# Will this change to a Trainium2 kernel pass its check?

The kernel runs 4 model parts in a row (falcon, t5enc, olmo, t5dec) on the 8 cores of one Trainium2 chip. It is written with Tile and Bass and kept as a source tree under src/, which a build step joins into one file. The check builds it, runs it in the instruction-level simulator with the race detector on, and compares the outputs with a reference. The source before the change passes.

## The change

~~~diff
--- a/src/common/handover.py
+++ b/src/common/handover.py
@@ -1,5 +1,4 @@
 from src.common.arena import BANKS, in_bytes
-from src.common.base import BF16, P
 from src.common.plan import PASSED
 class Rows:
     def __init__(self, tiles, per, width):
@@ -17,13 +16,6 @@
             mine = layer.mine(sync, out.shape[2])
             src = tile_.rearrange("p (g n) -> p g n", g=per)[:, :, mine]
             layer.stream.plain(out[:, per * n : per * n + per, :], src)
-    def keep(self, layer):
-        self.dram = layer.nc.dram_tensor(layer.name + "_x", [P * len(self), self.width], BF16)
-        for i in range(len(self)):
-            layer.stream.plain(self.dram[i * P : (i + 1) * P, :], self[i])
-    def own_rows(self, layer, out, n):
-        rows = self.dram.rearrange("(i r) d -> r i d", i=len(self))[layer.mine(layer.nc.sync, n), :, :]
-        layer.stream.plain(out, rows.rearrange("t i (b c) -> (t b) i c", b=P // n))
 class Step:
     def __init__(self, name, act, mbytes=0.0):
         self.name, self.act, self.mbytes = name, act, mbytes
--- a/src/olmo/attention.py
+++ b/src/olmo/attention.py
@@ -1,7 +1,7 @@
 from src.common.base import ALU, BF16, F32, P, cut_in, flat
 from src.common.exchange import BY_RANK, ROWS
 from src.common.norms import rsqrt_on_act, square_sum, sum_over_cores
-from src.common.psum import accumulate, add_turned, affine, turned
+from src.common.psum import accumulate, affine, turned
 from src.common.softmax import add_mask, exponents as exp_rows, row_max as max_rows
 from src.olmo.config import CW, D, E, EPS, H, KT, SM_SCALE
 def rope_tables(s, i, nm, g):
@@ -15,16 +15,8 @@
     v.tensor_tensor(out=sh[:, :, 0, :], in0=gh[:, :, 0, :], in1=sn, op=ALU.mult)
     minus = s.nsn[:, i, :].unsqueeze(1).to_broadcast([P, 2, 64])
     v.tensor_tensor(out=sh[:, :, 1, :], in0=gh[:, :, 1, :], in1=minus, op=ALU.mult)
-def channels(k):
-    h, j = divmod(k, 8)
-    return slice(1024 * h + j, 1024 * (h + 1), 8)
-def transpose_x(s, i, banks):
-    for q in range(4):
-        ps = s.bank(banks[q % len(banks)], [P, 4, P], F32, "xt")
-        add_turned(s.nc, ps, [s.x[i][:, channels(4 * q + j)] for j in range(4)], s.const.ident[:], True, True)
-        affine(s.nc, "act" if q % 2 else "dve", s.xT[:, 4 * q : 4 * q + 4, i * P : (i + 1) * P], ps[:])
 def project(s, ps, m, i, ks=range(KT)):
-    pairs = [(s.xT[:, k, i * P : (i + 1) * P], s.w[m][k]) for k in ks]
+    pairs = [(s.x[i][:, k, :], s.w[m][k]) for k in ks]
     accumulate(s.nc, ps[:], pairs, start=ks[0] == 0, stop=ks[-1] == KT - 1)
 def sum_squares(s, ps, i, j):
     square_sum(s.nc, s.tile("junk", [P, CW])[:], ps[:], s.stat[:, 2 * i + j : 2 * i + j + 1])
--- a/src/olmo/kernel.py
+++ b/src/olmo/kernel.py
@@ -4,9 +4,9 @@
 from src.common.psum import affine
 from src.olmo.attention import (
     exponents, heads_T, mix_heads, normalize, open_scores, probs_T, project, qk_scales, rope_tables, rotate, row_max,
-    scale_keys, scale_queries, scores, send_statistics, sum_squares, transpose_x,
+    scale_keys, scale_queries, scores, send_statistics, sum_squares,
 )
-from src.olmo.config import CW, KT, NT, T, TOK
+from src.olmo.config import CW, KT, NT, T
 from src.olmo.ffn import down, down_late_last, finish_hidden, gate_up, gate_up_open
 from src.olmo.final import (
     fold, norm_and_add, rows_for_all, rows_for_rank0, square_rows, store_rows_for_all, sum_partials,
@@ -17,28 +17,26 @@
     DEPTH, State, down_loads, early_steps, gate_up_loads, landings, load_pool_library, load_wo, make_late_constants,
     tiles,
 )
-from src.t5enc.plan import spare_landings
+from src.t5enc.plan import own_rows as own_rows_before, spare_landings
 def make(program, before):
     s = State(program)
     take(s, before, "o")
     return s, early_steps(s, before)
 def queries_keys_values(s, before, tail):
     take_over(s, before, "g", (EARLY_HEAP, *HEAPS))
-    tiles(s, before.rows, spare_landings(before))
+    tiles(s, before.turned, spare_landings(before))
     s.ex.open(sets(tail.sets), landings(s, tail.landings))
+    for i in range(NT):
+        s.ex.broadcast("own", s.xown[:, i, :], own_rows_before(before, i), group="own", rearrange="R (S t) c -> S (t R) c")
+    s.ex.arrive("own")
     load_pool_library(s)
     s.nc.scalar.preload_act_table_set("natural_log_exp_and_others")
     affine(s.nc, "act", s.nsn[:], s.sn, -1.0)
-    transpose_x(s, 0, (4, 5, 6, 7))
     q = [s.bank(0, [P, CW], F32, "q0")]
-    s.keep_warm(2, 2)
-    project(s, q[0], "w_q", 0, range(0, 8))
-    transpose_x(s, 1, (4, 5, 6, 7))
+    project(s, q[0], "w_q", 0)
     v = s.vps = [s.bank(4 + i, [P, CW], F32, f"v{i}") for i in range(NT)]
     load_wo(s)
     s.stream.load(gate_up_loads(s, 2), depth=DEPTH)
-    s.x.keep(s)
-    project(s, q[0], "w_q", 0, range(8, KT))
     sum_squares(s, q[0], 0, 0)
     for i in range(NT):
         rope_tables(s, i, "q", s.gq)
@@ -59,6 +57,7 @@
     s.stream.load(gate_up_loads(s, 3), depth=DEPTH)
     tail("W2")
     project(s, v[0], "w_v", 0, range(0, 4))
+    s.ex.settle("own")
     send_statistics(s, 6, "ssq")
     project(s, v[0], "w_v", 0, range(4, KT))
     s.nc.scalar.copy(s.v[0][:], v[0][:])
@@ -133,7 +132,6 @@
     s.stream.load(gate_up_loads(s, 4) + down_loads(s, (0, 1, 3)), after=s.sent, depth=DEPTH)
     take(s, before, "d")
     early[0].act(None)
-    s.x.own_rows(s, s.sbuf("xown", [P, NT, CW])[:], TOK)
     gate_up(s, first, range(0, 6), slice(P, T))
     gate_up_open(s, second)
     gate_up(s, second, range(0, 6))
--- a/src/olmo/oproj.py
+++ b/src/olmo/oproj.py
@@ -22,8 +22,8 @@
 def x_part(s, i, qs, banks):
     for q, b in zip(qs, banks):
         ps = s.x2ps[i, q] = s.bank(b, [P, 4, P], F32, "x2")
-        blocks = [s.x[i][:, r * CW + h : (r + 1) * CW : 2] for r in (2 * q, 2 * q + 1) for h in range(2)]
-        add_turned(s.nc, ps, blocks, s.const.ident[:], True, False)
+        x = s.x[i][:, 4 * q : 4 * q + 4, :]
+        s.nc.tensor.matmul(ps[:], s.const.ident[:], x, start=True, stop=False, skip_group_check=True)
 def y_norm(s, i):
     v = s.nc.vector
     ya = s.y_all[i]
--- a/src/olmo/plan.py
+++ b/src/olmo/plan.py
@@ -18,14 +18,15 @@
         40, y_all0=4160, y_all1=4160, part_all0=4096, y_own0=544, y_own1=544,
         ssq_all=512, part_all1_0=1024, part_all1_1=1024,
     ),
-    **in_a_row(163, xT=8192, wo=8192, qT=1024, kT=1024, v0=512, v1=512),
+    **in_a_row(171, wo=8192, qT=1024, kT=1024, v0=512, v1=512),
+    "xown": 182,
     **in_a_row(72, qr0=1024, qr1=1024, kr0=1024, kr1=1024),
 })
 EARLY_HEAP, HEAPS, LATE_HEAP = (76, 84), ((188, 192), (193.25, 194)), (24, 28)
 GU_STEPS = ("g0 u0 g1 u1", "g2 u2", "g3 u3", "g4", "u4 g5 u5 g6 u6")
 sets = lambda more: Block(
-    ["ssq", "mix0", "mix1", "y0", "y1", "part0", "part1", "part13", "rows0", *more],
-    groups=["parts", "y", "rows"],
+    ["own", "ssq", "mix0", "mix1", "y0", "y1", "part0", "part1", "part13", "rows0", *more],
+    groups=["own", "parts", "y", "rows"],
     like=dict(y0="ssq", part0="mix0", part1="mix1", rows0="ssq"),
 )
 
--- a/src/olmo/tiles.py
+++ b/src/olmo/tiles.py
@@ -32,6 +32,7 @@
     ones_where(g, fold[:, 8:], [[-1, P]], 0, 8, range(0, P * N_CORES, P))
 def tiles(s, x, mixed):
     s.x = x
+    s.sbuf("xown", [P, NT, CW])
     s.sbuf("ssq_all", [4 * N_CORES, P], F32)
     s.mix_all = [view.rearrange("p r (h t) -> p r h t", h=H) for view in mixed]
     s.y_all = s.several("y_all", NT, [P, N_CORES, YW], F32)
@@ -40,7 +41,6 @@
     s.part_all1 = s.several("part_all1_", 4, [P, 512])
     s.rows_all, s.out_all = (flat(t[:]).bitcast(BF16)[:, 0:D] for t in s.y_all)
     s.out_all = cut_in(s.out_all, N_CORES)
-    s.sbuf("xT", [P, KT, T])
     s.sbuf("stat", [P, 4], F32)
     s.sbuf("rsc", [P, 4], F32)
     s.sbuf("qT", [P, H, T])
@@ -53,7 +53,7 @@
         out=s.rsc[:, 0:1], in0=s.const.minus_half[:, 0:1], scalar1=1.0, scalar2=None, op0=ALU.mult
     )
 def landings(s, more):
-    shared = [s.ssq_all, *s.y_all, *s.y_own, s.part_all0, *s.part_all1]
+    shared = [s.xown, s.ssq_all, *s.y_all, *s.y_own, s.part_all0, *s.part_all1]
     return [t[:] for t in shared] + more
 def early_steps(s, before):
     s.w, s.wgu, s.wgu_tile, s.wd = {}, {}, {}, {}
@@ -77,11 +77,11 @@
     return loads
 def attention_weights(s, m):
     n = ("w_q", "w_k", "w_v").index(m)
-    src = s.ins[m].rearrange("(h p k) n -> h p k n", p=P, k=8)
+    src = s.ins[m].rearrange("(h r p j) n -> h p r (j n)", h=2, p=P, j=2)
     loads, s.w[m] = [], {}
     for h in range(2):
         t = s.over(f"{m}{h}", [P, 8, CW], kib=8 * n + 4 * h)
-        loads.append(Load(t[:], src[h]))
+        loads.append(Load(t[:].rearrange("p (r j) n -> p r (j n)", j=2), src[h], [t[:]]))
         s.w[m] |= {8 * h + k: t[:, k, :] for k in range(8)}
     return loads
 def load_wo(s):
--- a/src/t5enc/ffn.py
+++ b/src/t5enc/ffn.py
@@ -1,11 +1,11 @@
-from src.common.base import ACTF, ALU, P, cut_in, flat
+from src.common.base import ACTF, ALU, BF16, P, cut_in, flat
 from src.common.exchange import BY_RANK
-from src.common.psum import accumulate, add_turned, affine, product, times_row
+from src.common.psum import accumulate, add_turned, affine, product, times_row, turned
 from src.common.routes import rows_to_rank0, store_on_rank0
 from src.common.sections import gated_tiles
 from src.common.stream import cut
-from src.t5enc.config import DC, NF, NT, N_NEXT
-from src.t5enc.plan import out_view, part_view, ssq_group, xy_view
+from src.t5enc.config import DC, NF, NT
+from src.t5enc.plan import out_view, own_rows, part_view, ssq_group, xy_view
 from src.t5enc.wo import ffn_columns
 def ffn_up(e, i, j):
     nc, bank = e.nc, e.next_bank()
@@ -66,13 +66,13 @@
     add(half[:, 0:2, :], half[:, 0:2, :], half[:, 2:4, :])
     add(half[:, 0, :], half[:, 0, :], half[:, 1, :])
     add(own_rows(e, i), half[:, 0, :], e.res[i][:])
-def own_rows(e, i):
-    return e.outp[i % 2][:] if i < N_NEXT else out_view(e, i)[:, 0, :]
 def send_out(e, i):
-    if i < N_NEXT:
-        e.ex.gather(("out", i), out_view(e, i), own_rows(e, i), **BY_RANK)
-    else:
-        rows_to_rank0(e.ex, ("out", i), own_rows(e, i), lambda r: out_view(e, i)[:, r, :])
+    rows_to_rank0(e.ex, ("out", i), own_rows(e, i), lambda r: out_view(e, i)[:, r, :])
+def send_turned(e, i):
+    view = cut_in(e.next_bank()[:].bitcast(BF16)[:, 0 : 2 * P], 2)
+    blocks = [own_rows(e, i)[:, j:DC:2] for j in range(2)]
+    turned(e.nc, view, blocks, e.const.ident[:], cut_in(e.xtp[i][:], 2), "act")
+    e.ex.gather(("xt", i), xy_view(e, i), e.xtp[i][:], **BY_RANK)
 def store_out(e, i):
     store_on_rank0(e, cut(e.out[i * P : (i + 1) * P, :], flat(out_view(e, i)), 1024))
 
--- a/src/t5enc/kernel.py
+++ b/src/t5enc/kernel.py
@@ -6,10 +6,10 @@
 from src.common.sections import Relay
 from src.t5enc.attention import attend, mix, normalize, scores, softmax, transpose_p
 from src.t5enc.config import KT_D, NF, NT
-from src.t5enc.ffn import combine, down, ffn_unit, ffn_up, send_out, send_partials, store_out
+from src.t5enc.ffn import combine, down, ffn_unit, ffn_up, send_out, send_partials, send_turned, store_out
 from src.t5enc.plan import (
     ATTENTION, FEED_FORWARD, FREE_BANK, HAND_OVER, HAND_OVER_BANKS, O_BANK, PT_BANKS, SCORE_BANKS, SETS, START,
-    START_BANKS, TAIL_SETS, in_blocks, landings,
+    START_BANKS, TAIL_SETS, landings, tail_landings,
 )
 from src.t5enc.project import first_k, project_qk, project_v, row_broadcast, row_stats, scale_qk, transpose_x
 from src.t5enc.tiles import (
@@ -55,7 +55,7 @@
 class Tail:
     sets = TAIL_SETS
     def __init__(self, e):
-        self.e, self.steps, self.landings = e, feed_forward_steps(e), in_blocks(e)
+        self.e, self.steps, self.landings = e, feed_forward_steps(e), tail_landings(e)
     def __call__(self, script, *banks):
         self.e.use_banks(banks)
         run_script(script, self.steps)
@@ -130,6 +130,7 @@
         "T": lambda i: send_partials(e, i),
         "C": lambda i: combine(e, i),
         "R": lambda i: send_out(e, i),
+        "B": lambda i: send_turned(e, i),
         "W": lambda i: store_out(e, i),
     }
 
--- a/src/t5enc/plan.py
+++ b/src/t5enc/plan.py
@@ -13,7 +13,7 @@
     block=100, block2=120, block3=132, scratch=139, w_u=163, bias=183, v=201.875,
     **in_a_row(
         183, gu0=512, gu1=512, gu2=512, gl0=256, gl1=256, gl2=256, rb2_0=512, rb2_1=512,
-        outp0=512, outp1=512, sst0=512, sst1=512, res0=512, res1=512,
+        xtp0=512, xtp1=512, sst0=512, sst1=512, res0=512, res1=512,
     ),
 ))
 BLOCK, BLOCK2, BLOCK3, SCRATCH = 20 * 1024, 12 * 1024, 7 * 1024, 24 * 1024
@@ -45,9 +45,11 @@
 START_BANKS = (5, 6, 7, 0, 1, 2, 3, 4)
 PT_BANKS, O_BANK, FREE_BANK, SCORE_BANKS = (0, 1), 2, 3, (4, 6)
 HAND_OVER_BANKS = (4, 5, 6, 7, 3)
-KINDS = dict(mix=NT, xy=NT, part=3, out=2, ssq=len(SSQ_GROUPS))
+KINDS = dict(mix=NT, xy=NT, part=3, out=2, xt=N_NEXT, ssq=len(SSQ_GROUPS))
 SETS = Block([(kind, i) for kind, n in KINDS.items() for i in range(n)])
 TAIL_SETS = [(kind, i) for kind in ("part", "out") for i in range(KINDS[kind], NT)]
+def tail_landings(e):
+    return [e.block("part", 0), e.block2("part", 2), e.xyraw[:, 0, 0:16]]
 def landings(e):
     return in_blocks(e) + [t[:] for t in (e.mix01, *e.xy, *e.ssq)]
 def in_blocks(e):
@@ -63,7 +65,9 @@
 def xy_view(e, i):
     return cut_in(e.xy[i][:], 8)
 def out_view(e, i):
-    return xy_view(e, i) if i < N_NEXT else part_view(e, i - 2)
+    return (e.block("part", 0), e.block2("part", 2))[i] if i < N_NEXT else part_view(e, i - 2)
+def own_rows(e, i):
+    return out_view(e, i)[:, 0, :]
 def ssq_group(i):
     return next(n for n, group in enumerate(SSQ_GROUPS) if i in group)
 def ssq_view(e, i):
@@ -82,6 +86,6 @@
     A8 M3 A9 N4 P10 P11 X1 M4 A10 A11 F0 N5 O2 O3 M5
 """
 FEED_FORWARD = """
-    F1 X2 F2 F3 X3 O4 O5 X4 F4 X5 G1 Z0 Z1 Z2 Z5 D0 T0 G2 C0 R0 Z3 D1 T1 G3 C1 R1 Z6 W0 D2 T2 G4 W1 Z7 Z4 G5
+    F1 X2 F2 F3 X3 O4 O5 X4 F4 X5 G1 Z0 Z1 Z2 Z5 D0 T0 G2 C0 R0 Z3 D1 T1 B0 G3 C1 R1 Z6 W0 D2 T2 B1 G4 W1 Z7 Z4 G5
 """
 
--- a/src/t5enc/tiles.py
+++ b/src/t5enc/tiles.py
@@ -1,7 +1,7 @@
 from concourse import bass
 from src.common.arena import Region, Turns, in_bytes
-from src.common.base import F32, P
-from src.common.handover import Rows, load_step
+from src.common.base import F32, P, cut_in
+from src.common.handover import load_step
 from src.common.layer import Layer
 from src.common.norms import in_runs
 from src.common.softmax import exponents
@@ -52,11 +52,11 @@
     e.nmax, e.rinv = t("nmax", [P, 2 * 2 * NT], F32), t("rinv", [P, NT, HEADS], F32)
 def landing_tiles(e):
     e.xy = e.several("xy", NT, [P, 16 * P])
-    e.rows = Rows([t[:] for t in e.xy[:N_NEXT]], 1, D)
+    e.turned = [cut_in(t[:], KT_D) for t in e.xy[:N_NEXT]]
     e.ssq = [e.tile(f"ssq_in{n}", [P, 8 * 32 * len(group)]) for n, group in enumerate(SSQ_GROUPS)]
 def ffn_tiles(e):
     e.gu, e.gl, e.rb2 = e.several("gu", 3, [P, 2 * P]), e.several("gl", 3, [P, P]), e.several("rb2_", 2, [P, P], F32)
-    e.hid, e.outp = e.several("hid", NT, [P, NF * P]), e.several("outp", 2, [P, DC])
+    e.hid, e.xtp = e.several("hid", NT, [P, NF * P]), e.several("xtp", N_NEXT, [P, 2 * P])
     e.sst = e.several("sst", 2, [P, 8 * 32])
 def constants(e):
     nc = e.nc
~~~

## Review

The diff moves tiles in src/t5enc/plan.py: out0 and out1 go to block views, xtp replaces outp, and a set kind xt appears. What do the placements, SETS, TAIL_SETS, in_blocks and the view functions in that file say about which bytes each landing shares?

~~~text
$ cat -n src/t5enc/plan.py | sed -n '1,80p'
1	from src.common.arena import in_a_row, places, slots
2	from src.common.base import BF16, F32, P, cut_in
3	from src.common.exchange import Block
4	from src.t5enc.config import DC, KT_D, NT, N_NEXT, N_PB, N_PT, N_SN, SSQ_GROUPS, T
5	EARLY_HEAP, HEAP = (31, 32), (194, 201.875)
6	PLACES = places(dict(
7	    w_k=0, w_q=8, w_v=16, qt=28,
8	    w_d0=0, w_d1=16,
9	    xy=32,
10	    w_o=56, w_g=64, kt=84, xres=87, **in_a_row(90, mixq0=512, mixq1=512, mixt0=512, mixt1=512),
11	    mix01=92, hid=92,
12	    **in_a_row(92, res2=512, res3=512, res4=512, res5=512),
13	    block=100, block2=120, block3=132, scratch=139, w_u=163, bias=183, v=201.875,
14	    **in_a_row(
15	        183, gu0=512, gu1=512, gu2=512, gl0=256, gl1=256, gl2=256, rb2_0=512, rb2_1=512,
16	        outp0=512, outp1=512, sst0=512, sst1=512, res0=512, res1=512,
17	    ),
18	))
19	BLOCK, BLOCK2, BLOCK3, SCRATCH = 20 * 1024, 12 * 1024, 7 * 1024, 24 * 1024
20	IN_BLOCK = dict(
21	    mix=(slots(0, NT - 2, 4096), [8, 2 * P], BF16),
22	    xt=((0,), [KT_D // 2, T], BF16),
23	    pout=(slots(0, 2, 4096), [8, DC], BF16),
24	    half=((8192,), [4, DC], F32),
25	    part=((12288, 16384), [8, DC], BF16),
26	    rb=((12288,), [T], F32),
27	    xs=((16384,), [NT, DC], BF16),
28	)
29	IN_BLOCK2 = dict(
30	    xt=((0,), [KT_D // 2, T], BF16),
31	    part=(slots(0, 3, 4096), [8, DC], BF16),
32	)
33	IN_BLOCK3 = dict(
34	    part=((0,), [8, DC], BF16),
35	    xyraw=((4096,), [2, T], BF16),
36	)
37	_PB = N_SN * T * 4
38	_PT = _PB + N_PB * T * 2
39	IN_SCRATCH = dict(
40	    sn=(slots(0, N_SN, T * 4), [T], F32),
41	    pb=(slots(_PB, N_PB, T * 2), [NT, P], BF16),
42	    pt=(slots(_PT, N_PT, T * 2), [NT, P], BF16),
43	    junk=((_PT,), [8 * DC], BF16),
44	)
45	START_BANKS = (5, 6, 7, 0, 1, 2, 3, 4)
46	PT_BANKS, O_BANK, FREE_BANK, SCORE_BANKS = (0, 1), 2, 3, (4, 6)
47	HAND_OVER_BANKS = (4, 5, 6, 7, 3)
48	KINDS = dict(mix=NT, xy=NT, part=3, out=2, ssq=len(SSQ_GROUPS))
49	SETS = Block([(kind, i) for kind, n in KINDS.items() for i in range(n)])
50	TAIL_SETS = [(kind, i) for kind in ("part", "out") for i in range(KINDS[kind], NT)]
51	def landings(e):
52	    return in_blocks(e) + [t[:] for t in (e.mix01, *e.xy, *e.ssq)]
53	def in_blocks(e):
54	    return [e.xs[:, NT - 1, DC - 16 :], e.xt[1][:, 0, 0:16], e.xyraw[:, 0, 0:16]]
55	def part_view(e, i):
56	    if i in (0, NT - 1):
57	        return e.block("part", 1 if i == 0 else 0)
58	    return e.block2("part", i - 1) if i < 4 else e.block3("part")
59	def mix_view(e, i):
60	    return e.block("mix", i - 2) if i > 1 else e.mix01[:, i, :].rearrange("p (r f) -> p r f", r=8)
61	def spare_landings(e):
62	    return [e.block("part", 0), e.block2("part", 0)]
63	def xy_view(e, i):
64	    return cut_in(e.xy[i][:], 8)
65	def out_view(e, i):
66	    return xy_view(e, i) if i < N_NEXT else part_view(e, i - 2)
67	def ssq_group(i):
68	    return next(n for n, group in enumerate(SSQ_GROUPS) if i in group)
69	def ssq_view(e, i):
70	    n = ssq_group(i)
71	    view = e.ssq[n][:].rearrange("p (r k c) -> p r k c", r=8, c=32)
72	    return view[:, :, SSQ_GROUPS[n].index(i), :]
73	START = """
74	    T0 U0 B1 T1 U1 B1 K0 T2 R0 K1 E R1 U2 E T3 K2 R2 E U3 T4 K3 R3 U4 E T5 K4 R4 K5 E U5
75	    R5 E Q0 V0
76	"""
77	ATTENTION = """
78	    L0 S0 Q2 S1 Q1 P0 V5 S2 V1 P1 V4 S3 V3 P2 S4 V2 L1 P3 S5 A0 Q3 A1 N0 P4 M0 A2 P5 S6 Q4 S7 A3 N1
79	    Q5 P6 M1 S8 A4 Y0 P7 Y3 A5 S9 N2 O0 P8 A6 X0 S10 H1 A7 M2 N3 P9 S11 O1
80	"""
~~~

In the diff out_view puts out0 on block part 0, which part_view (lines 55 to 58) also gives to part 5, and out1 on block2 part 2, which part 3 and out 5 share; mix 5 lies at block 12288 too. From the Block import at line 3: how do sets, groups, open and arrive order such landings across cores?

~~~text
$ cat -n src/common/exchange.py | sed -n '1,80p'
1	from contextlib import ExitStack
2	from concourse import bass
3	from src.common.base import CORES, ENG, WHOLE_CHIP
4	from src.common.ordering import follow, note_own_send, skip_own_sends, skip_triggers
5	from src.common.routes import address, arms
6	BY_RANK = dict(repeat="R p f -> S p R f")
7	ROWS = dict(repeat="R p f -> S (R p) f")
8	SPREAD = dict(repeat="R (i j) f -> S (R i) (j f)", sizes={"i": 16, "j": 8})
9	class Block:
10	    def __init__(self, sets, groups=(), like=()):
11	        self.sets, self.groups, self.like = list(sets), list(groups), dict(like)
12	        assert len(set(self.sets)) == len(self.sets) and set(self.like) <= set(self.sets)
13	        self.slots = len(self.sets) - len(self.like) + len(self.groups)
14	class Set:
15	    def __init__(self, slot):
16	        self.slot, self.triggers = slot, []
17	        self.forget()
18	    def expect(self, count, into, ranks=range(CORES)):
19	        for rank in ranks:
20	            self.owed[rank] += count
21	            self.into[rank].append(into)
22	    def forget(self):
23	        self.owed, self.into = dict.fromkeys(range(CORES), 0), {r: [] for r in range(CORES)}
24	class Group:
25	    def __init__(self, slot):
26	        self.slot, self.due, self.sources = slot, dict.fromkeys(range(CORES), 0), {r: [] for r in range(CORES)}
27	    def note(self, rank, source, count):
28	        self.due[rank] += count
29	        self.sources[rank].append(source)
30	class Exchange:
31	    def __init__(self, tc):
32	        self.tc, self.nc, self.cc, self._open = tc, tc.nc, None, None
33	    def open(self, block, landings):
34	        assert self._open is None, "the block before is still open"
35	        self._open, landings = ExitStack(), list(landings)
36	        self.cc = self._open.enter_context(
37	            self.tc.collective(replica_groups=WHOLE_CHIP, sems=block.slots, shared_outs=landings)
38	        )
39	        free, self._sets = iter(self.cc.sems), {}
40	        for name in block.sets:
41	            shared = name in block.like
42	            self._sets[name] = Set(self._sets[block.like[name]].slot if shared else next(free))
43	        self._groups = {name: Group(next(free)) for name in block.groups}
44	    def close(self):
45	        for name in self._groups:
46	            self.settle(name)
47	        owing = [name for name, one in self._sets.items() if any(one.owed.values())]
48	        assert not owing, f"nobody awaits {owing}"
49	        self._open.close()
50	        self._open = None
51	    def broadcast(self, name, dst, src, *, group=None, **pattern):
52	        one, group = self._sets[name], group and self._groups[group]
53	        one.expect(self.cc.remote_dma_broadcast_einops(
54	            dst, src, remote_sem=one.slot, local_sem=group.slot if group else None, **pattern
55	        ), dst)
56	        one.triggers.append(self.cc.last_trigger.ins)
57	        note_own_send(self.tc, self.cc.last_trigger.ins)
58	        if group:
59	            for rank in range(CORES):
60	                group.note(rank, src, self.nc.gpsimd.remote_dma_broadcast_local_sem_inc)
61	    def arrive(self, name, into=None, hold=False):
62	        one = self._sets[name]
63	        owed, landed = set(one.owed.values()), one.into[0]
64	        assert len(owed) == 1, f"{name} brings the cores different counts: {one.owed}"
65	        one.forget()
66	        return self.cc.wait_inc(one.slot, *owed, acquire=landed if into is None else into, block_collective=hold)
67	    def arrive_on(self, rank, *names):
68	        for one in (self._sets[name] for name in names):
69	            self.cc.wait_inc(one.slot, one.owed[rank], acquire=one.into[rank])
70	    def forget(self, *names):
71	        for name in names:
72	            self._sets[name].forget()
73	    def gather(self, name, dst, src, **how):
74	        self.broadcast(name, dst, src, **how)
75	        return self.arrive(name)
76	    def skip_own(self, name, inst):
77	        skip_triggers(self.tc, inst.ins, self._sets[name].triggers)
78	    def send(self, name, moves, *, group=None, then=None, apart=False, behind=()):
79	        group, plans = group and self._groups[group], {rank: moves(rank) for rank in range(CORES)}
80	        set_of = lambda rank: self._sets[name(rank) if callable(name) else name]
~~~

Lines 36 to 38 open a collective whose shared_outs are the landings; lines 61 to 66 arrive by one wait over the summed count of a set, and lines 58 to 60 note group sources. From settle at line 46: what does it wait for?

~~~text
$ cat -n src/common/exchange.py | sed -n '78,140p'
78	    def send(self, name, moves, *, group=None, then=None, apart=False, behind=()):
79	        group, plans = group and self._groups[group], {rank: moves(rank) for rank in range(CORES)}
80	        set_of = lambda rank: self._sets[name(rank) if callable(name) else name]
81	        for rank, plan in plans.items():
82	            lanes = [engine for engines, _, _ in plan for engine in engines]
83	            assert len(set(lanes)) == len(lanes), (rank, lanes)
84	            for engines, src, to in plan:
85	                for dst_rank, landing in to:
86	                    set_of(rank).expect(len(engines), landing, [dst_rank])
87	                if group:
88	                    group.note(rank, src, len(engines))
89	        for arm, rank in arms(self.tc, [ENG.Pool]):
90	            sem, fused = set_of(rank).slot.sem, []
91	            for engines, src, to in plans[rank]:
92	                found = [(landing, *address(arm, dst_rank, engines)) for dst_rank, landing in to]
93	                into = [bass.Dst(landing, rid=rid, pnc=pnc, write_sem=sem) for landing, rid, pnc, _ in found]
94	                fused.append(bass.RemoteDMATransfer(dma_engine_mask=found[0][3], srcs=[src], dsts=into))
95	            if fused:
96	                sent = self.cc.remote_dma_fused(fused, local_sem=group.slot if group else None)
97	                if apart:
98	                    skip_own_sends(self.tc, sent.ins, "it shares no bytes with the broadcasts before it")
99	                for one in behind:
100	                    follow(self.tc, sent.ins, one.ins, "leave the DMA engines to the loads")
101	            if then:
102	                then(rank)
103	    def settle(self, name):
104	        group = self._groups[name]
105	        due, group.due = group.due, dict.fromkeys(range(CORES), 0)
106	        if not any(due.values()):
107	            return
108	        sources, group.sources = group.sources, {r: [] for r in range(CORES)}
109	        def wait(count, aps):
110	            return self.cc.wait_inc(group.slot, count, acquire_for_writing=aps, block_collective=True)
111	        if len(set(due.values())) == 1:
112	            every = []
113	            for ap in (ap for r in range(CORES) for ap in sources[r]):
114	                if not any(ap is one for one in every):
115	                    every.append(ap)
116	            return wait(due[0], every)
117	        for _, rank in arms(self.tc, [ENG.Pool]):
118	            if due[rank]:
119	                wait(due[rank], sources[rank])
~~~

The lines before showed that open passes block.slots and shared_outs to collective and leaves the meaning to the library. Where in the library are collective, shared_outs, wait_inc, block_collective and the broadcast's group handled, so that the guard on a landing can be read?

~~~text
$ grep -rnE 'shared_outs|def wait_inc|block_collective|def collective|remote_dma_broadcast_einops|last_trigger' lib/concourse
(library or docs, not printed)
~~~

Settle waits on the group count for writing to its sources (lines 103 to 119); the library grep named integration.py:7088 for collective, and open_sends.py:656 for block_collective. The hazards still open are the part 3 landing on out1's rows, mix 5 against out0's bytes, xtp reuse and xown's bytes. In src/t5enc/kernel.py, where does the tail split and the first block close?

~~~text
$ cat -n src/t5enc/kernel.py | sed -n '14,93p'
14	from src.t5enc.project import first_k, project_qk, project_v, row_broadcast, row_stats, scale_qk, transpose_x
15	from src.t5enc.tiles import (
16	    Encoder, constants, early_steps, early_tiles, ffn_tiles, landing_tiles, load_down, load_rest, tiles,
17	)
18	from src.t5enc.wo import ffn_columns, ffn_row, ffn_row_on_pool, ffn_stats, project_o, residual_t, send_xy
19	def make(program, before):
20	    e = Encoder(program)
21	    take(e, before, "up")
22	    early_tiles(e)
23	    return e, early_steps(e)
24	def attention(e, before):
25	    take_over(e, before, "down")
26	    tiles(e, before.rows)
27	    e.relay = Relay(e.tc, "ffn", ("sum", "scale", "gate", "product"))
28	    banks = e.eight_banks()
29	    e.use_banks([banks[n] for n in START_BANKS])
30	    constants(e)
31	    e.x.own_columns(e, e.xs)
32	    load_rest(e)
33	    start(e)
34	    landing_tiles(e)
35	    for ssq in e.ssq:
36	        e.nc.gpsimd.memset(ssq[:], 0.0)
37	    ones_where(e.nc.gpsimd, e.flip[:], [[1, P]], 1 - P, 1)
38	    e.ex.open(SETS, landings(e))
39	    e.pt_bank = [e.bank(n, [P, 512], name="pt") for n in PT_BANKS]
40	    e.o_bank = e.bank(O_BANK, [P, 512], name="o")
41	    e.use_banks([e.bank(FREE_BANK, [P, 512], name="free")])
42	    e.s = [e.bank(n, [P, 1024], name="s") for n in SCORE_BANKS]
43	    run_script(ATTENTION, attention_steps(e))
44	def feed_forward(e, early):
45	    e.last_matmul = None
46	    ffn_tiles(e)
47	    banks = e.eight_banks()
48	    e.pt_bank, e.o_bank = [banks[n] for n in PT_BANKS], banks[O_BANK]
49	    steps = {**attention_steps(e), **feed_forward_steps(e), "Z": lambda n: early[n].act(e.last_matmul)}
50	    e.use_banks([banks[n] for n in HAND_OVER_BANKS])
51	    run_script(HAND_OVER, steps)
52	    e.use_banks(banks)
53	    run_script(FEED_FORWARD, steps)
54	    e.ex.close()
55	class Tail:
56	    sets = TAIL_SETS
57	    def __init__(self, e):
58	        self.e, self.steps, self.landings = e, feed_forward_steps(e), in_blocks(e)
59	    def __call__(self, script, *banks):
60	        self.e.use_banks(banks)
61	        run_script(script, self.steps)
62	def start(e):
63	    evacs, first = [], []
64	    def project_k(i):
65	        if i == 0:
66	            first.extend(e.next_bank() for _ in range(2))
67	            first_k(e, first, 0, KT_D // 2)
68	        elif i == 1:
69	            first_k(e, first, KT_D // 2, KT_D)
70	            evacs.extend(lambda n=n, bank=bank: scale_qk(e, 1, n, bank) for n, bank in enumerate(first))
71	        else:
72	            evacs.append(project_qk(e, 1, i))
73	    run_script(START, {
74	        "B": lambda n: idle(e.nc, e.next_bank()[:], e.const.ident, n),
75	        "T": lambda i: transpose_x(e, i),
76	        "U": lambda i: row_stats(e, i),
77	        "R": lambda i: row_broadcast(e, e.split[:, 2 * i : 2 * i + 2], e.rb[:, i * P : (i + 1) * P]),
78	        "K": project_k,
79	        "E": lambda: evacs.pop(0)(),
80	        "Q": lambda i: project_qk(e, 0, i)(),
81	        "V": lambda b: project_v(e, b)(),
82	    })
83	def attention_steps(e):
84	    def unit(u):
85	        scores(e, u)
86	        softmax(e, u)
87	    return {
88	        "S": unit,
89	        "P": lambda u: transpose_p(e, u),
90	        "A": lambda u: attend(e, u),
91	        "N": lambda i: normalize(e, i),
92	        "M": lambda i: mix(e, i),
93	        "H": lambda i: e.ex.arrive(("mix", i), hold=True),
~~~

Line 53 runs FEED_FORWARD and line 54 closes the block; the tail steps follow under a second open from queries_keys_values. In src/olmo/kernel.py, which tail scripts, arrivals and settle points stand between the new own broadcast, which reads out0 and out1, and the send of part 3 that overwrites out1's bytes?

~~~text
$ cat -n src/olmo/kernel.py | sed -n '24,103p'
24	    return s, early_steps(s, before)
25	def queries_keys_values(s, before, tail):
26	    take_over(s, before, "g", (EARLY_HEAP, *HEAPS))
27	    tiles(s, before.rows, spare_landings(before))
28	    s.ex.open(sets(tail.sets), landings(s, tail.landings))
29	    load_pool_library(s)
30	    s.nc.scalar.preload_act_table_set("natural_log_exp_and_others")
31	    affine(s.nc, "act", s.nsn[:], s.sn, -1.0)
32	    transpose_x(s, 0, (4, 5, 6, 7))
33	    q = [s.bank(0, [P, CW], F32, "q0")]
34	    s.keep_warm(2, 2)
35	    project(s, q[0], "w_q", 0, range(0, 8))
36	    transpose_x(s, 1, (4, 5, 6, 7))
37	    v = s.vps = [s.bank(4 + i, [P, CW], F32, f"v{i}") for i in range(NT)]
38	    load_wo(s)
39	    s.stream.load(gate_up_loads(s, 2), depth=DEPTH)
40	    s.x.keep(s)
41	    project(s, q[0], "w_q", 0, range(8, KT))
42	    sum_squares(s, q[0], 0, 0)
43	    for i in range(NT):
44	        rope_tables(s, i, "q", s.gq)
45	        rope_tables(s, i, "k", s.gk)
46	    tail("C2 R2")
47	    rotate(s, q[0], "q", 0, s.qr[0])
48	    q.append(s.bank(2, [P, CW], F32, "q1"))
49	    project(s, q[1], "w_q", 1)
50	    sum_squares(s, q[1], 1, 0)
51	    rotate(s, q[1], "q", 1, s.qr[1])
52	    k = [s.bank(1, [P, CW], F32, "k0"), s.bank(3, [P, CW], F32, "k1")]
53	    project(s, k[0], "w_k", 0)
54	    sum_squares(s, k[0], 0, 1)
55	    rotate(s, k[0], "k", 0, s.kr[0])
56	    project(s, k[1], "w_k", 1)
57	    sum_squares(s, k[1], 1, 1)
58	    rotate(s, k[1], "k", 1, s.kr[1])
59	    s.stream.load(gate_up_loads(s, 3), depth=DEPTH)
60	    tail("W2")
61	    project(s, v[0], "w_v", 0, range(0, 4))
62	    send_statistics(s, 6, "ssq")
63	    project(s, v[0], "w_v", 0, range(4, KT))
64	    s.nc.scalar.copy(s.v[0][:], v[0][:])
65	    tail("D3 T3", *lent(s, 7, 6))
66	def lent(s, *banks):
67	    return [s.bank(n, [P, 512], name="tail") for n in banks]
68	def attention(s):
69	    qk_scales(s, 6)
70	    kh = [scale_keys(s, i, s.kr[i]) for i in range(NT)]
71	    qh = [scale_queries(s, i, s.qr[i]) for i in range(NT)]
72	    s.space.end_heap(*in_bytes(EARLY_HEAP)[0])
73	    open_scores(s, 0, (2, 3))
74	    project(s, s.vps[1], "w_v", 1, range(0, 5))
75	    heads_T(s, kh[0], s.kT, 0, 0, "dve")
76	    heads_T(s, qh[0], s.qT, 0, 1, "act")
77	    heads_T(s, kh[1], s.kT, 1, 4, "dve")
78	    heads_T(s, qh[1], s.qT, 1, 7, "act")
79	    scores(s, 0)
80	    open_scores(s, 1, (6, 0))
81	    scores(s, 1)
82	    row_max(s, 0, 0)
83	    row_max(s, 0, 1)
84	    exponents(s, 0, 0)
85	    exponents(s, 0, 1)
86	    row_max(s, 1, 0)
87	    project(s, s.vps[1], "w_v", 1, range(5, 11))
88	    s.keep_warm(1, 1)
89	    normalize(s, 0, 0)
90	    normalize(s, 0, 1)
91	    exponents(s, 1, 0)
92	    row_max(s, 1, 1)
93	    exponents(s, 1, 1)
94	    probs_T(s, 0, (4, 1))
95	    mix_heads(s, 0, (2, 3))
96	    project(s, s.vps[1], "w_v", 1, range(11, KT))
97	    s.nc.scalar.copy(s.v[1][:], s.vps[1][:])
98	    s.x2T = s.over("x2T", [P, KT, T], kib=0)
99	    s.keep_warm(1, 0)
100	    normalize(s, 1, 0)
101	    normalize(s, 1, 1)
102	    probs_T(s, 1, (4, 5))
103	    mix_heads(s, 1, (6, 7))
~~~

Lines 60 to 65 put send_statistics for ssq, then tail D3 T3; the change inserts settle of own before the ssq send. Does send_statistics arrive with hold, so that a core sends part 3 only after every core settled its own broadcast, or does the wait leave later sends free?

~~~text
$ cat -n src/olmo/attention.py | sed -n '18,62p'
18	def channels(k):
19	    h, j = divmod(k, 8)
20	    return slice(1024 * h + j, 1024 * (h + 1), 8)
21	def transpose_x(s, i, banks):
22	    for q in range(4):
23	        ps = s.bank(banks[q % len(banks)], [P, 4, P], F32, "xt")
24	        add_turned(s.nc, ps, [s.x[i][:, channels(4 * q + j)] for j in range(4)], s.const.ident[:], True, True)
25	        affine(s.nc, "act" if q % 2 else "dve", s.xT[:, 4 * q : 4 * q + 4, i * P : (i + 1) * P], ps[:])
26	def project(s, ps, m, i, ks=range(KT)):
27	    pairs = [(s.xT[:, k, i * P : (i + 1) * P], s.w[m][k]) for k in ks]
28	    accumulate(s.nc, ps[:], pairs, start=ks[0] == 0, stop=ks[-1] == KT - 1)
29	def sum_squares(s, ps, i, j):
30	    square_sum(s.nc, s.tile("junk", [P, CW])[:], ps[:], s.stat[:, 2 * i + j : 2 * i + j + 1])
31	def rotate(s, src, nm, i, out):
32	    v = s.nc.vector
33	    a = s.tile("rot_a", [P, CW], F32)
34	    b = s.tile("rot_b", [P, CW], F32)
35	    ca, sa = getattr(s, f"ca_{nm}{i}"), getattr(s, f"sa_{nm}{i}")
36	    v.tensor_tensor(out=a[:], in0=src[:], in1=ca[:], op=ALU.mult)
37	    ph = src[:].rearrange("p (h f e) -> p h f e", f=2, e=64)
38	    sh = sa[:].rearrange("p (h f e) -> p h f e", f=2, e=64)
39	    bh = b[:].rearrange("p (h f e) -> p h f e", f=2, e=64)
40	    for f in range(2):
41	        v.tensor_tensor(out=bh[:, :, 1 - f, :], in0=ph[:, :, f, :], in1=sh[:, :, f, :], op=ALU.mult)
42	    v.tensor_tensor(out=out[:], in0=a[:], in1=b[:], op=ALU.add)
43	def send_statistics(s, bank, name):
44	    nc = s.nc
45	    ps = s.bank(bank, [4, P], F32, "st")
46	    nc.tensor.transpose(ps[:], s.stat[:], s.const.identf[:])
47	    row = s.sbuf("statT", [4, P], F32)
48	    affine(nc, "act", row[:], ps[:])
49	    s.ex.gather(name, s.ssq_all[:], row[:], **ROWS)
50	def qk_scales(s, bank):
51	    ps = s.bank(bank, [P, 4], F32, "tot")
52	    first = sum_over_cores(s.nc, ps[:], s.ssq_all[:], s.sel4[:])
53	    rsqrt_on_act(s.nc, s.rsc[:], ps[:], D, EPS)
54	    return first
55	def scale_queries(s, i, qr):
56	    qh = s.over(f"qh{i}", [P, CW], kib=3 + i)
57	    affine(s.nc, "act", qh[:], qr[:], s.rsc[:, 2 * i : 2 * i + 1])
58	    return qh
59	def scale_keys(s, i, kr):
60	    kh = s.over(f"kh{i}", [P, CW], kib=3.5 + i)
61	    engine, scale = (s.nc.vector, s.nc.gpsimd)[i], s.rsc[:, 2 * i + 1 : 2 * i + 2]
62	    engine.tensor_scalar(out=kh[:], in0=kr[:], scalar1=scale, scalar2=SM_SCALE, op0=ALU.mult, op1=ALU.mult)
~~~

Line 49 gathers ssq, and exchange.py line 75 arrives without hold, so nothing read yet makes the part 3 send on a core wait for other cores' ssq. combine sits in src/t5enc/ffn.py, from which the diff moves own_rows to plan.py. How do send_partials and combine in that file arrive, hold or order their sends and landings?

~~~text
$ cat -n src/t5enc/ffn.py | sed -n '36,78p'
36	    if i + 1 < NT:
37	        done["product", 3] = [e.ssq[ssq_group(i + 1)], e.sst[(i + 1) % 2]]
38	    gu, gl = lambda j: e.gu[j % 3], lambda j: e.gl[j % 3]
39	    with e.relay.section(done):
40	        gated_tiles(
41	            e.relay, nc, NF, 3,
42	            products=lambda j: gate_and_up(e, banks[j], i, j),
43	            scale=lambda j: times_row(nc, cut_in(gu(j)[:], 2), cut_in(banks[j][:, 0 : 2 * P], 2), e.rb2[i % 2][:]),
44	            activate=lambda j: nc.scalar.activation(out=gl(j)[:], in_=gu(j)[:, 0:P], func=ACTF.Gelu_apprx_tanh),
45	            multiply=lambda j: nc.vector.tensor_tensor(hid_column(e, i, j), gl(j)[:], gu(j)[:, P : 2 * P], ALU.mult),
46	            beside=lambda j: ffn_columns(e, i + 1) if j == 3 and i + 1 < NT else None,
47	        )
48	def down(e, i):
49	    nc, out, bank = e.nc, flat(e.block("pout", i)), e.next_bank()
50	    residual = [e.xyraw[:, m, i * P : (i + 1) * P] for m in range(2)]
51	    add_turned(nc, cut_in(bank[:, 0:DC], 2), residual, e.const.ident[:], True, True)
52	    e.res[i] = e.tile(f"res{i}", [P, DC])
53	    affine(nc, "act", e.res[i][:], bank[:, 0:DC])
54	    for n in range(4):
55	        bank, cols = e.next_bank(), slice(512 * n, 512 * n + 512)
56	        pairs = ((hid_column(e, i, k), e.w_d[k][:, cols]) for k in range(NF))
57	        e.last_matmul = accumulate(nc, bank[:], pairs)
58	        affine(nc, "dve" if n == 3 else "act", out[:, cols], bank[:])
59	def send_partials(e, i):
60	    e.ex.broadcast(("part", i), part_view(e, i), e.block("pout", i), rearrange="R p S f -> S p R f")
61	    e.ex.arrive(("part", i))
62	def combine(e, i):
63	    part, half = part_view(e, i), e.block("half")
64	    add = lambda out, a, b: e.nc.vector.tensor_tensor(out, a, b, ALU.add)
65	    e.arrived = add(half, part[:, 0:4, :], part[:, 4:8, :])
66	    add(half[:, 0:2, :], half[:, 0:2, :], half[:, 2:4, :])
67	    add(half[:, 0, :], half[:, 0, :], half[:, 1, :])
68	    add(own_rows(e, i), half[:, 0, :], e.res[i][:])
69	def own_rows(e, i):
70	    return e.outp[i % 2][:] if i < N_NEXT else out_view(e, i)[:, 0, :]
71	def send_out(e, i):
72	    if i < N_NEXT:
73	        e.ex.gather(("out", i), out_view(e, i), own_rows(e, i), **BY_RANK)
74	    else:
75	        rows_to_rank0(e.ex, ("out", i), own_rows(e, i), lambda r: out_view(e, i)[:, r, :])
76	def store_out(e, i):
77	    store_on_rank0(e, cut(e.out[i * P : (i + 1) * P, :], flat(out_view(e, i)), 1024))
~~~

Lines 59 to 61 send part with no hold and no group, so the part 3 send is free unless a wait holds the queue. The library grep named integration.py and open_sends.py:656. What do the library lines about block_collective in integration.py say of a wait without it, for sends behind it?

~~~text
$ grep -rnE block_collective lib/concourse/kernels/custom_comms/integration.py
(nothing)
~~~

No line of integration.py names block_collective, so the wait is defined elsewhere. What do the docs say of block_collective, and of sends behind a wait without it?

~~~text
$ grep -rnE block_collective docs
(nothing)
~~~

The docs do not name block_collective either, so the stalling of a later send is unread. Which library lines outside open_sends.py:656 use block_collective, and what do they show about a wait without it?

~~~text
$ grep -rnE 'block_collective|holds? (back|up) (every|later|the)|acquire_for_writing' lib/concourse
(library or docs, not printed)
~~~

The hits point to tile.py lines 607 to 806: a wait on a block's own slot without block_collective executes nothing itself, while with the flag it executes as a Pool wait ahead of the same collective's later sends. In tile.py lines 733 to 806, does a wait without block_collective order later triggers in any other way?

~~~text
$ cat -n lib/concourse/tile.py | sed -n '733,808p'
(library or docs, not printed)
~~~

tile.py lines 745 to 749 say that by default a wait on a block's own slot executes nothing itself, and with block_collective it is a Pool wait that the same collective's later sends stay behind. The part 3 send therefore waits for no peer's ssq. Still open: the check in open_sends.py, the count of semaphore slots, and 182 KiB for xown. Does the check report a race between the own broadcast and the part 3 landing?

## Verdict

1. The change puts out1 on block2 part 2, which part_view gives to part 3 (plan.py 55-58), and out0 on block part 0, which is also part 5. After the second open, each core broadcasts its own rows from both.
2. Before, own rows lay in outp and x came from xy, so no part landing met a source still being read.
3. Reads before the open, such as W1 on rank 0, likely finish first, because tail_landings names both views. The own broadcast follows the open, so that guard does not cover it.
4. Settle (exchange.py 109-116) holds a core's ssq send until its own broadcast has read its sources. A peer can learn this from the ssq arrival.
5. send_statistics gathers without hold (attention.py 49, exchange.py 75), and tile.py 745-749 says such a wait executes nothing on Pool. T3 (kernel.py 65) sends part 3 with no hold (ffn.py 59-61). D3 (ffn.py 48-58) reads no ssq_all, and qk_scales, its reader, is traced later.
6. A fast core can thus write part 3 over a slow core's out1 rows while their broadcast still reads them. This weighs most and likely fires as a data race.
7. The change's weight order, 1024h+256r+2p+j, matches block 8h+2r+j of the gathered x, so values likely agree.
8. Unread and open: xown's bytes at 182 KiB, slot counts, mix 5 against out0, pout reuse, and a build refusal from open_sends.py.

Forecast: data race.

## The check

~~~text
tile_stack_falcon_t5_olmo_t5dec.py: 49 modules, 3450 lines
E   concourse.bass_interp.WorkerRaceCondition: Worker process crashed during simulation: 2 (exit code 1), 4 (exit code 1), 5 (exit code 1), 6 (exit code 1), 7 (exit code 1), 8 (exit code 1)
E   Worker 2 raised bass_rust.RaceCondition: Multi-core race on block2_13843: prior op issued by core 0, current op issued by core 1 (detected on core 1)
E   READ(block2_13843) without proper synchronization with prior op WRITE(block2_13843) that updates collective_2_88 to 78, but this READ only waited on collective_2_88 >= 72.
E   Prior Instruction I-18238 :  PL RemoteDMABroadcastHostgenTriggerAnt wait:S[Activation_88]>=279 out=[dt.bfloat16@block2_13843_set+4096:[[6144, 128], [1, 2048]]] in=[dt.bfloat16@block_13842_set+2048:[[10240, 128], [1, 2048]]] contiguous_bytes=512 remote_sem=119 remote_sem_name=collective_2_88 local_sem_update=SyncUpdate(sync_type='semaphore', id=168, ant_name='DMAHOSTGEN1_88', update_mode='sem-add-imm', update_value=16, update_reg=None) src_stride_d=512 src_stride_i=262144 src_stride_j=0 dst_stride_s=512 dst_stride_i=262144 dst_stride_j=0 dim_i=128 dim_j=1 dst_shared=False cce=0 cce_dtype=0 replica_group_size=8 port_peer_only=False  layer=timed_kernel
E   Current Instruction I-17649 :  PL RemoteDMABroadcastHostgenTriggerAnt out=[dt.bfloat16@xown_17623_set+256:[[512, 128], [1, 256]]] in=[dt.bfloat16@block2_13843_set+4096:[[6144, 128], [1, 256]]] contiguous_bytes=512 remote_sem=140 remote_sem_name=collective_23_88 local_sem_update=SyncUpdate(sync_type='semaphore', id=126, ant_name='collective_9_88', update_mode='sem-add-imm', update_value=16, update_reg=None) src_stride_d=4194304 src_stride_i=262144 src_stride_j=0 dst_stride_s=262144 dst_stride_i=2097152 dst_stride_j=0 dim_i=16 dim_j=1 dst_shared=False cce=0 cce_dtype=0 replica_group_size=8 port_peer_only=False  layer=timed_kernel
E   Prior WRITE AP: PhysicalAccessPattern(ap=[[6144, 128], [1, 256]], offset=4096, dtype=dt.bfloat16, dynamic_ap_info=None, memref='block2_13843', memsetref='block2_13843_set', shape_register=None, bass_ap=None)
E   Current READ AP: PhysicalAccessPattern(ap=[[6144, 16], [1, 256]], offset=4096, dtype=dt.bfloat16, dynamic_ap_info=None, memref='block2_13843', memsetref='block2_13843_set', shape_register=None, bass_ap=None)
E   Shadow view of prior WRITE:1479
E   Shadow view of current READ:2507
E   Prior Instruction Traceback:
E     File "test_sim_stack_falcon_t5_olmo_t5dec.py", line 1161, in test_tile_stack_falcon_t5_olmo_t5dec
E       _rtest()
E     File "test_sim_stack_falcon_t5_olmo_t5dec.py", line 867, in test_tile_stack_falcon_t5_olmo_t5dec
E       _ret = tile_stack_falcon_t5_olmo_t5dec_kernel(tc, ins, outs)
E     File "src/main.py:18, in tile_stack_falcon_t5_olmo_t5dec_kernel
E       run(common_layer__Program(tc, ins, outs, sbuf, psum))
E     File "src/main.py:28, in run
E       olmo_kernel__queries_keys_values(c, b, tail)
E     File "src/olmo/kernel.py:64, in olmo_kernel__queries_keys_values
E       tail("D3 T3", *olmo_kernel__lent(s, 7, 6))
E     File "src/t5enc/kernel.py:61, in __call__
E       common_ordering__run_script(script, self.steps)
E     File "src/common/ordering.py:19, in common_ordering__run_script
E       steps[word[0]](*([int(word[1:])] if word[1:] else []))
E     File "src/t5enc/kernel.py:130, in <lambda>
E       "T": lambda i: t5enc_ffn__send_partials(e, i),
E     File "src/t5enc/ffn.py:60, in t5enc_ffn__send_partials
E       e.ex.broadcast(("part", i), t5enc_plan__part_view(e, i), e.block("pout", i), rearrange="R p S f -> S p R f")
E     File "src/common/exchange.py:53, in broadcast
E       one.expect(self.cc.remote_dma_broadcast_einops(
E     File "concourse/tile.py", line 989, in remote_dma_broadcast_einops
E     File "concourse/bass.py", line 830, in remote_dma_broadcast_einops
E   Current Instruction Traceback:
E     File "test_sim_stack_falcon_t5_olmo_t5dec.py", line 1161, in test_tile_stack_falcon_t5_olmo_t5dec
E       _rtest()
E     File "test_sim_stack_falcon_t5_olmo_t5dec.py", line 867, in test_tile_stack_falcon_t5_olmo_t5dec
E       _ret = tile_stack_falcon_t5_olmo_t5dec_kernel(tc, ins, outs)
E     File "src/main.py:18, in tile_stack_falcon_t5_olmo_t5dec_kernel
...
E     File "concourse/bass.py", line 830, in remote_dma_broadcast_einops
E   caused by RuntimeError: in instruction I-17649: OpDebugInfo(OpDebugInfoData { op_name: None, tensorizer_id: None, filename: Some("tile_stack_falcon_t5_olmo_t5dec.py"), lineno: Some(327), bass_funcname: Some("common_exchange__Exchange.broadcast"), kernel_name: Some("test_tile_stack_falcon_t5_olmo_t5dec:timed_kernel"), 
E   (The other workers' errors are in this exception's `raised`, and on stderr.)
1 failed
~~~

## Finding the cause

The check does report it: it names the part 3 trigger writing block2 at element 4096 and the own broadcast reading it, from core 0 to core 1. Who else calls send_statistics or uses ssq_all, and where do other arrivals use hold, so that a hold there can be placed safely?

~~~text
$ grep -rnE 'send_statistics|ssq_all|hold=True|settle\(|hold=' src
src/common/exchange.py:46:            self.settle(name)
src/common/exchange.py:61:    def arrive(self, name, into=None, hold=False):
src/common/exchange.py:103:    def settle(self, name):
src/common/planner.py:117:    def settle(self, name, group, sent, us, prio):
src/common/planner.py:119:        return self.op(name, {"pool": (0.1, lambda: self.ex.settle(group))}, [a], prio, scope=name)
src/t5dec/kernel.py:77:    st.ex.settle("mix1")
src/t5dec/kernel.py:89:    st.ex.settle("mem")
src/olmo/plan.py:19:        ssq_all=512, part_all1_0=1024, part_all1_1=1024,
src/olmo/attention.py:35:def send_statistics(s, bank, name):
src/olmo/attention.py:41:    s.ex.gather(name, s.ssq_all[:], row[:], **ROWS)
src/olmo/attention.py:44:    first = sum_over_cores(s.nc, ps[:], s.ssq_all[:], s.sel4[:])
src/olmo/tiles.py:36:    s.sbuf("ssq_all", [4 * N_CORES, P], F32)
src/olmo/tiles.py:56:    shared = [s.xown, s.ssq_all, *s.y_all, *s.y_own, s.part_all0, *s.part_all1]
src/olmo/kernel.py:7:    scale_keys, scale_queries, scores, send_statistics, sum_squares,
src/olmo/kernel.py:60:    s.ex.settle("own")
src/olmo/kernel.py:61:    send_statistics(s, 6, "ssq")
src/olmo/kernel.py:112:    s.ex.arrive("y0", hold=True)
src/olmo/kernel.py:113:    s.ex.settle("y")
src/olmo/kernel.py:116:    s.ex.arrive("y1", hold=True)
src/olmo/kernel.py:178:    early[1].act(s.ex.settle("rows"))
src/falcon/tokens.py:54:        k.x_read.append(k.settle(f"settle_{tag}", tag, share[tag], 22.0, 8.5))
src/falcon/kernel.py:36:    settled = [k.settle(f"settle_h2_{s}", "h2", k.h2_in[s], 8.0 if s else 4.0, 8.5) for s in range(NS - 1)]
src/t5enc/kernel.py:93:        "H": lambda i: e.ex.arrive(("mix", i), hold=True),
~~~

The grep answers that send_statistics has one caller, src/olmo/kernel.py line 61, directly behind the settle of own, and that y0, y1 and, in step H of t5enc (H1 in ATTENTION), mix 1 already arrive with hold=True. With the ssq arrival executed on Pool, does the check still find the part 3 landing unordered with the own broadcast, or does another fault come up?

The message names a race on block2: core 0's part 3 trigger I-18238 writes element 4096 on the peers, and core 1's own broadcast I-17649 reads the same bytes there as out1's own rows. The change set this off by making out_view(e, 1) block2 part 2, the place of part 3, and by broadcasting own_rows_before(before, 1) after the second open. Its settle of own counts a core's own broadcasts and no peer's. On core 0, send_statistics gathers ssq without hold, so nothing executes on Pool to keep T3 behind core 1's ssq. Core 0 may send part 3 before core 1's broadcast has read its source. A held ssq arrival closes the chain: read, local count, settle, ssq send, ssq arrival, part 3.

~~~diff
--- a/src/olmo/attention.py
+++ b/src/olmo/attention.py
@@ -38,7 +38,8 @@
     nc.tensor.transpose(ps[:], s.stat[:], s.const.identf[:])
     row = s.sbuf("statT", [4, P], F32)
     affine(nc, "act", row[:], ps[:])
-    s.ex.gather(name, s.ssq_all[:], row[:], **ROWS)
+    s.ex.broadcast(name, s.ssq_all[:], row[:], **ROWS)
+    s.ex.arrive(name, hold=True)
 def qk_scales(s, bank):
     ps = s.bank(bank, [P, 4], F32, "tot")
     first = sum_over_cores(s.nc, ps[:], s.ssq_all[:], s.sel4[:])
~~~

The race between the own broadcast and the part 3 landing should be gone, since every part 3 trigger then follows the ssq of all cores on Pool. Part 5 on out0 is traced later and gets the same order. No deadlock is expected, because no core needs part 3 before it sends ssq. The check likely passes.

~~~text
tile_stack_falcon_t5_olmo_t5dec.py: 49 modules, 3451 lines
Relative error of output 0 in the simulator: 4.741e-03
Relative error of output 1 in the simulator: 6.382e-03
Relative error of output 2 in the simulator: 7.224e-03
Relative error of output 3 in the simulator: 8.187e-03
1 passed
~~~

## Why

The change makes out_view(e, 1) block2 part 2, which part_view also gives to part 3, and broadcasts out1's own rows from there after the second open. In src/olmo/kernel.py, settle("own") precedes a core's own ssq send, but send_statistics gathered ssq without hold, so the later T3 send did not wait for peers' ssq. The RaceCondition names core 0's part 3 trigger writing block2 and core 1's own broadcast reading it. With the ssq arrival held, and nothing else changed, the check passed. The runs do not isolate whether out0 and part 5 would also have raced.

In these runs, settling own before ssq left part 3 unordered with a peer's read of the shared bytes until the ssq arrival was held; the source before the change passed without that hold, with out1's own rows in outp1.

Read before the verdict: src/t5enc/plan.py:1-80, src/common/exchange.py:1-80, src/common/exchange.py:78-140, src/t5enc/kernel.py:14-93, src/olmo/kernel.py:24-103, src/olmo/attention.py:18-62, src/t5enc/ffn.py:36-78, lib/concourse/tile.py:733-808.
